# Will this change to a Trainium2 kernel pass its check?

The kernel runs 3 model parts in a row (loftr, wavlm, wan) on the 8 cores of one Trainium2 chip. It is written with Tile and Bass and kept as a source tree under src/, which a build step joins into one file. The check builds it, runs it in the instruction-level simulator with the race detector on, and compares the outputs with a reference. The source before the change passes.

## The change

~~~diff
--- a/src/common/attend.py
+++ b/src/common/attend.py
@@ -1,7 +1,7 @@
 from concourse import mybir
 from src.common import softmax
 BF16 = mybir.dt.bfloat16
-def weights(h, k, *, score, banks, p, pT, neg, total, turn_banks):
+def weights(h, k, *, score, banks, p, pT, neg, total, turn_banks, extra=lambda: 0):
     nc, pe, act, dve = h.nc, h.pe, h.act, h.dve
     scored = []
     for b, bank in enumerate(banks):
@@ -24,7 +24,9 @@
     maxima(1)
     ready = [normal(0)]
     maxima(2)
-    ready += [normal(1), normal(2)]
+    ready.append(normal(1))
+    made = extra()
+    ready.append(normal(2))
     for part, bank in enumerate(turn_banks):
         view = bank[:, 0:384].bitcast(BF16)
         for i in range(3):
@@ -37,5 +39,5 @@
         lane, copy = (act, nc.scalar.copy) if part else (dve, nc.vector.tensor_copy)
         lane.wait(pe, turned)
         done[part] = (lane, lane.up(copy(pT[:, part * 6 : part * 6 + 6, :], view.rearrange("p (a t) -> p a t", t=128))))
-    return done
+    return done, made
 
--- a/src/common/stream.py
+++ b/src/common/stream.py
@@ -8,8 +8,8 @@
         self.turn = 0
         self.at = {}
     @contextmanager
-    def block(self, h, name, gate=None, small=None):
-        with h.section(name, [*self.ring, *([small] if small else [])]):
+    def block(self, h, name, gate=None, small=()):
+        with h.section(name, [*self.ring, *small]):
             if gate is not None:
                 sp = self.tc.nc.sync
                 h.sp.up(sp.keepalive_nop([sp.lower_ap(gate[:])]))
--- a/src/schedule.py
+++ b/src/schedule.py
@@ -21,7 +21,7 @@
     arena = Arena(nc)
     h = Hands(tc)
     s = Stream(tc)
-    s.small, s.rows, s.late, s.v = (Lane(tc, None, n) for n in ("small", "rows", "late", "v"))
+    s.small, s.rows, s.late, s.bias = (Lane(tc, None, n) for n in ("small", "rows", "late", "bias"))
     k = arena.plan(consts.ROWS)
     l, w, n = arena.plan(loftr_plan.ROWS), arena.plan(wavlm_plan.ROWS), arena.plan(wan_plan.ROWS)
     ins = {name: v[:] for name, v in ins.items()}
@@ -30,7 +30,7 @@
     y0_all = nc.dram_tensor("y0_all", [8, 80, 768], BF16)
     y1_all = nc.dram_tensor("y1_all", [8, 64, 768], BF16)
     loftr.opening(h, s, k, l, ins)
-    with s.block(h, "stream_loftr", small=s.late):
+    with s.block(h, "stream_loftr", small=[s.late]):
         wan_loads.mem_rows(s, n, ins)
         wan_loads.cross_columns(s, n, ins)
         wan_loads.bias_rows(s.late, nc.sync, n, ins)
@@ -43,13 +43,12 @@
     exchange.scatter(tc, (l["l_pab"][:, :], l["l_pre"][:, :]), pattern=exchange.ROWS)
     loftr.inside(h, k, l)
     wan.mem_columns(h, k, n)
-    with s.block(h, "stream_wavlm", gate=l["l_pab"], small=s.late):
+    with s.block(h, "stream_wavlm", gate=l["l_pab"], small=[s.late, s.bias]):
         loftr_front.later_loads(s, l, ins, ("mdown",))
-        wavlm_loads.bias_loads(s.late, nc.sync, w, ins)
+        wavlm_loads.bias_loads(s.bias, nc.sync, w, ins)
         wavlm_loads.loads(s, w, ins, ("k", "v", "q"))
         wavlm_loads.small_loads(h, s.late, nc.sync, k, w, ins)
         wan_loads.vector_rows(h, s.late, nc.sync, k["rows2"], ins)
-        wan_loads.slot_columns(h, s, n, ins)
     loftr.closing(h, k, l, n)
     with s.block(h, "stream_wavlm_o"):
         wavlm_loads.loads(s, w, ins, ("o",))
@@ -58,15 +57,15 @@
     loftr.rows_out(h, k, l)
     wavlm.vector_table(h, k, w)
     wan.keep_warm(h, k, 10)
-    exchange.quiet_gather(
-        tc, n["n_kv2g"][:, :, :, :, :].rearrange("p t a r c -> p (t a) r c"), flat(n["n_kvs2"], "p t a c -> p (t a) c"),
-        "R p j c -> S p j R c", w["w_vg"][:, :, :])
     wavlm.attention(h, k, w, l["l_y"], l["l_y"][:, :, 0:NA])
-    with s.block(h, "stream_mod", gate=w["w_vg"], small=s.late):
+    with s.block(h, "stream_mod", gate=w["w_vg"], small=[s.late]):
         wavlm_loads.ffn_loads(s, w, ins)
         wan_loads.mod_columns(s, n, ins, 0)
         wan_loads.mod_columns(s, n, ins, 1)
         wan_loads.late_small(h, s.late, nc.sync, n, ins)
+    exchange.quiet_gather(
+        tc, n["n_kv2g"][:, :, :, :, :].rearrange("p t a r c -> p (t a) r c"), flat(n["n_kvs2"], "p t a c -> p (t a) c"),
+        "R p j c -> S p j R c", w["w_vg"][:, :, :])
     exchange.gather(tc, *((flat(w[f"w_xg{c}"]), flat3(w[f"w_nb{c}"])) for c in range(2)))
     wan.cond(h, k, n)
     wan.modulation(h, k, n)
@@ -74,28 +73,29 @@
     exchange.gather(tc, (n["n_modg"][:, :].rearrange("p (r c) -> p r c", r=8), n["n_msend"][:, :]), stream="mod")
     exchange.quiet_gather(tc, y0_all[:, :, :], l["l_ynat"][:, :], "R p f -> S R p f", w["w_xg1"][:, :, :, :])
     with s.block(h, "stream_slots", gate=w["w_xg1"]):
-        wan_loads.square(s, n, ins, "cq", range(0, 3))
+        wan_loads.slot_columns(h, s, n, ins)
+        wan_loads.square(s, n, ins, "cq", range(0, 1))
     wavlm.feed_forward(h, k, w)
     exchange.scatter(tc, *((flat(w[f"w_parts{c}"]), flat(w[f"w_part{c}"])) for c in range(2)))
     wan.spread(h, k, n)
     wan.fold(h, n, range(0, 3))
     wan.keep_warm(h, k, 8)
     with s.block(h, "stream_o", gate=w["w_parts1"]):
-        wan_loads.square(s, n, ins, "cq", range(3, 4))
+        wan_loads.square(s, n, ins, "cq", range(1, 2))
     wavlm.finish(h, k, w)
     wan.input_norm(h, k, n, w)
     exchange.gather(tc, (flat(n["n_ng"]), flat3(n["n_wn"])))
     wan.fold(h, n, range(3, 6))
     wan.keep_warm(h, k, 12)
     with s.block(h, "stream_cq", gate=n["n_ng"]):
-        wan_loads.square(s, n, ins, "o", range(0, 2))
+        wan_loads.square(s, n, ins, "cq", range(2, 4))
     wan.queries_keys(h, k, n)
     exchange.gather(tc, (n["n_sg"][:, :], n["n_srow"][:, :]), pattern="R p f -> S (R p) f")
     wan.values_rope(h, k, n)
     wan.keep_warm(h, k, 6, bank=5)
     with s.block(h, "stream_co", gate=n["n_sg"]):
-        wan_loads.square(s, n, ins, "o", range(2, 4))
-        wan_loads.square(s, n, ins, "co", range(0, 3))
+        wan_loads.square(s, n, ins, "o", range(0, 4))
+        wan_loads.square(s, n, ins, "co", range(0, 1))
     wan.self_attention(h, k, n)
     exchange.scatter(tc, (flat(n["n_recv"]), flat(n["n_send"])))
     wan.normal_keys(h, k, n)
@@ -104,7 +104,7 @@
     wan.zeros(h, n)
     wavlm.rows_out(h, k, w)
     with s.block(h, "stream_last", gate=n["n_recv"]):
-        wan_loads.square(s, n, ins, "co", range(3, 4))
+        wan_loads.square(s, n, ins, "co", range(1, 4))
     wan.token_stages(h, k, n, w)
     with s.block(h, "stream_ffn"):
         wan_loads.feed_forward(s, n, ins)
--- a/src/wan/tokens.py
+++ b/src/wan/tokens.py
@@ -72,7 +72,7 @@
                 start=hh == 0, stop=hh == 1, skip_group_check=True,
             )
         return ins
-    done = attend.weights(
+    done, _ = attend.weights(
         h, k, score=score, banks=h.bank[0:3], p=t["n_p2"], pT=t["n_pT2"], neg=t["n_neg"], total=t["n_tot"], turn_banks=h.bank[3:5]
     )
     for part in range(2):
--- a/src/wavlm/attend.py
+++ b/src/wavlm/attend.py
@@ -5,22 +5,23 @@
 def window_attention(h, k, t):
     nc, pe, act, dve = h.nc, h.pe, h.act, h.dve
     first = (h.me(nc.tensor) // 4) * 4
-    mine = h.me(nc.gpsimd) // 4
+    mine = h.me(nc.vector) // 4
     vg = t["w_vg"][:, :, :].rearrange("p (w a b) f -> p w a b f", w=2, a=2)
-    for b in range(2):
-        ins = nc.gpsimd.tensor_copy(t["w_vn"][b * 64 : b * 64 + 64, :, :], vg[:, mine, :, b, :])
-    values = h.pool.up(ins)
-    h.pool.holds(t["w_vn"], t["w_vg"], at=values)
+    def window_values():
+        for b in range(2):
+            ins = nc.vector.tensor_copy(t["w_vn"][b * 64 : b * 64 + 64, :, :], vg[:, mine, :, b, :])
+        return dve.up(ins)
     def score(pair, out):
         nc.tensor.matmul(out, lhsT=k["flip"][:, :], rhs=t["w_pos"][:, pair, :], start=True, stop=False, skip_group_check=True)
         return nc.tensor.matmul(
             out, lhsT=t["w_qbd"][:, pair, :, :], rhs=t["w_kg"][:, bass.ds(first, 4), pair, :], start=False, stop=True,
             skip_group_check=True,
         )
-    done = attend.weights(
-        h, k, score=score, banks=h.bank[0:3], p=t["w_p"], pT=t["w_pT"], neg=t["w_neg"], total=t["w_sum"], turn_banks=h.bank[3:5],
+    done, values = attend.weights(
+        h, k, extra=window_values, score=score, banks=h.bank[0:3], p=t["w_p"], pT=t["w_pT"], neg=t["w_neg"], total=t["w_sum"], turn_banks=h.bank[3:5],
     )
-    pe.wait(h.pool, values)
+    pe.wait(dve, values)
+    dve.holds(t["w_vg"], at=values)
     for part in range(2):
         bank = h.bank[part]
         pe.wait(*done[part])
~~~

## Review

The diff moves the quiet_gather that writes n_kv2g and names w_vg behind the block stream_mod, moves slot_columns into stream_slots, and moves the w_vn copy from Pool to the DVE. Where are the tiles w_vg, w_vn, n_kv2g and n_kvs2 placed, written, read and released, and where are slot_columns and the lane bias used?

~~~text
$ grep -rnE 'w_vg|w_vn|n_kv2g|n_kvs2|slot_columns|n_slot|w_xg1|s\.late|s\.bias|quiet_gather' src
src/wan/tokens.py:84:                v = t["n_kv2g"][:, rt, 1, :, :].rearrange("p r c -> p (r c)")
src/wan/layer.py:37:        h.pe.holds(t["n_kv2g"], k["ident"], *h.bank[0:3])
src/wan/crosskv.py:36:        lane.holds(t["n_kvs2"], at=lane.up(copy(t["n_kvs2"][:, tt, :, :], bank[:, 0:384].rearrange("p (a c) -> p a c", a=2))))
src/wan/crosskv.py:38:    return t["n_kv2g"][:, tt, 0, :, :].rearrange("p r c -> p (r c)")
src/wan/plan.py:19:    ("n_kvs2", [128, 2, 2, 192], BF16, "AC", 31232),
src/wan/plan.py:20:    ("n_kv2g", [128, 2, 2, 8, 192], BF16, "WM", 0),
src/wan/loads.py:33:def slot_columns(h, s, t, ins):
src/wavlm/plan.py:15:    ("w_vn", [128, 2, 768], BF16, "WF", 4608),
src/wavlm/plan.py:16:    ("w_vg", [64, 8, 768], BF16, "AC", 0),
src/wavlm/attend.py:9:    vg = t["w_vg"][:, :, :].rearrange("p (w a b) f -> p w a b f", w=2, a=2)
src/wavlm/attend.py:11:        ins = nc.gpsimd.tensor_copy(t["w_vn"][b * 64 : b * 64 + 64, :, :], vg[:, mine, :, b, :])
src/wavlm/attend.py:13:    h.pool.holds(t["w_vn"], t["w_vg"], at=values)
src/wavlm/attend.py:31:                    bank[:, i * 128 : (i + 1) * 128], lhsT=t["w_vn"][:, rt, pair * 128 : (pair + 1) * 128],
src/schedule.py:24:    s.small, s.rows, s.late, s.v = (Lane(tc, None, n) for n in ("small", "rows", "late", "v"))
src/schedule.py:33:    with s.block(h, "stream_loftr", small=s.late):
src/schedule.py:36:        wan_loads.bias_rows(s.late, nc.sync, n, ins)
src/schedule.py:46:    with s.block(h, "stream_wavlm", gate=l["l_pab"], small=s.late):
src/schedule.py:48:        wavlm_loads.bias_loads(s.late, nc.sync, w, ins)
src/schedule.py:50:        wavlm_loads.small_loads(h, s.late, nc.sync, k, w, ins)
src/schedule.py:51:        wan_loads.vector_rows(h, s.late, nc.sync, k["rows2"], ins)
src/schedule.py:52:        wan_loads.slot_columns(h, s, n, ins)
src/schedule.py:57:    exchange.gather(tc, (flat(w["w_kg"]), flat3(w["w_ks"])), (w["w_vg"][:, :, :], w["w_vs"][:, :]))
src/schedule.py:61:    exchange.quiet_gather(
src/schedule.py:62:        tc, n["n_kv2g"][:, :, :, :, :].rearrange("p t a r c -> p (t a) r c"), flat(n["n_kvs2"], "p t a c -> p (t a) c"),
src/schedule.py:63:        "R p j c -> S p j R c", w["w_vg"][:, :, :])
src/schedule.py:65:    with s.block(h, "stream_mod", gate=w["w_vg"], small=s.late):
src/schedule.py:69:        wan_loads.late_small(h, s.late, nc.sync, n, ins)
src/schedule.py:75:    exchange.quiet_gather(tc, y0_all[:, :, :], l["l_ynat"][:, :], "R p f -> S R p f", w["w_xg1"][:, :, :, :])
src/schedule.py:76:    with s.block(h, "stream_slots", gate=w["w_xg1"]):
src/schedule.py:112:    exchange.quiet_gather(tc, y1_all[:, :, :], w["w_ynat"][:, :], "R p f -> S R p f", n["n_hg3"][:, :, :, :])
src/common/exchange.py:12:def quiet_gather(tc, dst, src, pattern, after):
~~~

The grep places n_kvs2 in space AC at 31232, n_kv2g in WM at 0, w_vn in WF at 4608 and w_vg in AC at 0; it shows n_kv2g read in src/wan/tokens.py and crosskv.py, slot_columns at src/wan/loads.py:33, and s.bias on no line of the old tree. Which tiles of src/wan/plan.py share the bytes of n_kvs2 and n_kv2g?

~~~text
$ cat -n src/wan/plan.py | sed -n '1,75p'
1	from src.common.arena import BF16, F32
2	ROWS = [
3	    ("n_wmod", [128, 12, 1152], BF16, "W1", 36864),
4	    *((f"n_wo{q}", [128, 3, 1536], BF16, "W1", 9216 * q) for q in range(4)),
5	    *((f"n_wcq{q}", [128, 3, 1536], BF16, "W1", 36864 + 9216 * q) for q in range(4)),
6	    *((f"n_wco{q}", [128, 3, 1536], BF16, "W2", 9216 * q) for q in range(4)),
7	    ("n_wup", [128, 12, 560], BF16, "W1", 0),
8	    ("n_wdown", [112, 5, 1536], BF16, "W1", 13440),
9	    *((f"n_hg{c}", [128, 8, 3, 64], BF16, "W1", 36864 + 3072 * c) for c in range(4)),
10	    *((f"n_part{c}", [128, 8, 3, 64], BF16, "W1", 49152 + 3072 * c) for c in range(4)),
11	    *((f"n_parts{c}", [128, 8, 3, 64], BF16, "W1", 61440 + 3072 * c) for c in range(4)),
12	    ("n_raw", [128, 12, 3, 256], BF16, "W1", 0),
13	    ("n_wckv", [128, 12, 384], BF16, "WM", 18432),
14	    ("n_wf", [128, 6, 6, 128], BF16, "WF", 0),
15	    ("n_mem", [128, 2, 1536], BF16, "W2", 36864),
16	    ("n_memT", [128, 12, 256], BF16, "W2", 27648),
17	    ("n_junk", [128, 1536], BF16, "AC", 33472),
18	    ("n_junk32", [128, 2, 3, 128], F32, "W2", 30720),
19	    ("n_kvs2", [128, 2, 2, 192], BF16, "AC", 31232),
20	    ("n_kv2g", [128, 2, 2, 8, 192], BF16, "WM", 0),
21	    ("n_k2T", [128, 12, 256], BF16, "WM", 12288),
22	    ("n_modg", [128, 72], F32, "CK", 15456),
23	    ("n_mods", [128, 72], F32, "CK", 15744),
24	    ("n_sc", [128, 12], BF16, "CK", 16032),
25	    ("n_mod0", [128, 12], BF16, "CK", 16064),
26	    ("n_bslot", [128, 8], F32, "CK", 16096),
27	    ("n_btmp", [128, 6], F32, "CK", 16320),
28	    ("n_msend", [128, 9], F32, "CK", 16160),
29	    ("n_gg", [128, 12], F32, "CK", 16224),
30	    ("n_r2", [128, 2], F32, "CK", 16288),
31	    ("n_bias", [12, 4, 128], BF16, "CK", 7264),
32	    ("n_bckv", [1, 384], BF16, "CK", 5152),
33	    ("n_wn", [128, 6, 64], BF16, "AC", 29888),
34	    ("n_ng", [128, 8, 6, 64], BF16, "W2", 18432),
35	    ("n_csn", [128, 12, 64], BF16, "W1", 64512),
36	    ("n_dup", [128, 12, 128], BF16, "W2", 24576),
37	    ("n_cs", [128, 2, 768], BF16, "WM", 24576),
38	    ("n_kq", [128, 1792], BF16, "AC", 0),
39	    ("n_rot", [128, 1792], BF16, "AC", 3584),
40	    ("n_sqr", [128, 2, 512], BF16, "AC", 7168),
41	    ("n_t1", [128, 2, 512], BF16, "AC", 9216),
42	    ("n_t2", [128, 2, 512], BF16, "AC", 33472),
43	    ("n_rk", [128, 512], F32, "AC", 11264),
44	    ("n_p", [128, 3, 512], BF16, "AC", 13312),
45	    ("n_v", [128, 4, 256], BF16, "AC", 16384),
46	    ("n_pT", [128, 4, 768], BF16, "WM", 18432),
47	    ("n_srow", [1, 1024], BF16, "AC", 25280),
48	    ("n_sg", [8, 1024], BF16, "AC", 31424),
49	    ("n_neg", [128, 6], F32, "AC", 23296),
50	    ("n_tot", [128, 6], F32, "AC", 23328),
51	    ("n_rq", [128, 6], F32, "AC", 23360),
52	    ("n_send", [128, 8, 2, 64], BF16, "AC", 18432),
53	    ("n_recv", [128, 8, 2, 64], BF16, "AC", 20480),
54	    ("n_mixB", [128, 4, 64], BF16, "AC", 22784),
55	    ("n_x2", [128, 12, 64], F32, "W2", 36864),
56	    ("n_x2b", [128, 12, 64], BF16, "W2", 39936),
57	    ("n_x3", [128, 12, 64], F32, "W2", 41472),
58	    ("n_x3b", [128, 12, 64], BF16, "W2", 44544),
59	    ("n_q2p", [128, 6, 4, 64], BF16, "AC", 0),
60	    ("n_p2", [128, 6, 256], BF16, "AC", 3072),
61	    ("n_pT2", [128, 12, 128], BF16, "AC", 6144),
62	    ("n_cmix", [128, 12, 64], BF16, "AC", 9216),
63	    ("n_c", [128, 12, 64], F32, "AC", 10752),
64	    ("n_sq", [128, 12, 64], BF16, "AC", 13824),
65	    ("n_n", [128, 12, 64], BF16, "AC", 15360),
66	    *((f"n_h3{c}", [128, 3, 64], BF16, "AC", 16896 + 384 * c) for c in range(4)),
67	    ("n_rs", [128, 64], F32, "AC", 22528),
68	    ("n_hid", [112, 5, 512], BF16, "WM", 18432),
69	    ("n_y", [128, 12, 64], BF16, "AC", 0),
70	    ("n_ynat", [128, 768], BF16, "AC", 3072),
71	    ("n_yall", [128, 8, 768], BF16, "WM", 0),
72	]
~~~

Plan lines 19 and 20 put n_kvs2 at AC 31232 with 2*2*192*2 = 1536 bytes, so to 32768, and n_kv2g at WM 0 with 2*2*8*192*2 = 12288 bytes; n_sg, from 31424, overlaps n_kvs2, and n_wn ends below it, at 30656. The n_kvs2 bytes must now survive wavlm.attention. Which WavLM tiles lie in AC 31232 to 32768 and WM 0 to 12288?

~~~text
$ cat -n src/wavlm/plan.py | sed -n '1,60p'
1	from src.common.arena import BF16, F32
2	ROWS = [
3	    ("w_wk", [128, 6, 768], BF16, "W2", 0),
4	    ("w_wv", [128, 6, 768], BF16, "W2", 9216),
5	    ("w_wq", [128, 6, 768], BF16, "W2", 18432),
6	    ("w_wo", [128, 6, 768], BF16, "W2", 27648),
7	    ("w_wup", [128, 6, 384], BF16, "W2", 36864),
8	    ("w_wdown", [128, 3, 768], BF16, "W2", 41472),
9	    ("w_bias", [6, 5, 128], BF16, "CK", 10336),
10	    ("w_bv", [1, 768], BF16, "CK", 11616),
11	    ("w_mixT", [128, 6, 64], BF16, "CK", 13152),
12	    ("w_vs", [64, 768], BF16, "CK", 13920),
13	    ("w_pos", [128, 6, 256], BF16, "WF", 0),
14	    ("w_qbd", [128, 6, 2, 64], BF16, "WF", 3072),
15	    ("w_vn", [128, 2, 768], BF16, "WF", 4608),
16	    ("w_vg", [64, 8, 768], BF16, "AC", 0),
17	    ("w_kg", [128, 8, 6, 64], BF16, "AC", 12288),
18	    ("w_ks", [128, 6, 64], BF16, "AC", 18432),
19	    ("w_neg", [128, 6], F32, "AC", 19200),
20	    ("w_sum", [128, 6], F32, "AC", 19232),
21	    ("w_x1", [128, 6, 64], F32, "AC", 19456),
22	    ("w_x1b", [128, 6, 64], BF16, "AC", 20992),
23	    ("w_rs", [128, 64], F32, "AC", 21760),
24	    ("w_sq", [128, 6, 64], BF16, "AC", 22016),
25	    ("w_p", [128, 6, 256], BF16, "AC", 25280),
26	    ("w_pT", [128, 12, 128], BF16, "AC", 28352),
27	    ("w_c", [128, 6, 64], F32, "AC", 31424),
28	    ("w_n", [128, 6, 64], F32, "AC", 32960),
29	    *((f"w_nb{c}", [128, 3, 64], BF16, "AC", 34496 + 384 * c) for c in range(2)),
30	    ("w_hid", [128, 3, 512], BF16, "AC", 35264),
31	    *((f"w_xg{c}", [128, 8, 3, 64], BF16, "W2", 3072 * c) for c in range(2)),
32	    *((f"w_part{c}", [128, 8, 3, 64], BF16, "W2", 6144 + 3072 * c) for c in range(2)),
33	    *((f"w_parts{c}", [128, 8, 3, 64], BF16, "W2", 12288 + 3072 * c) for c in range(2)),
34	    ("w_x2", [128, 6, 64], F32, "AC", 25280),
35	    ("w_x2b", [128, 6, 64], BF16, "AC", 26816),
36	    ("w_y", [128, 6, 64], BF16, "AC", 27584),
37	    ("w_ynat", [64, 768], BF16, "AC", 28352),
38	]
~~~

WavLM plan line 26 puts w_pT at AC 28352 with 12*128*2 = 3072 bytes, to 31424, and line 27 puts w_c at 31424 to 32960; both overlap n_kvs2 at 31232 to 32768, which the moved quiet_gather now reads after wavlm.attention. How does Arena place tiles over each other, what bounds lives, and where are Hands, section and holds?

~~~text
$ grep -rnE 'class |def |tile\(|alloc|release|add_dep|raw' src/common
src/common/warm.py:1:def warm(h, k, bank, count):
src/common/warm.py:6:def filler(h, k, bank):
src/common/warm.py:7:    def fill(count):
src/common/arena.py:4:def region_starts():
src/common/arena.py:11:class Arena:
src/common/arena.py:12:    def __init__(self, nc):
src/common/arena.py:15:        self.fence = nc.alloc_sbuf_tensor("arena", [128, TOTAL], mybir.dt.uint8, align_bytes=32)
src/common/arena.py:17:    def place(self, name, shape, dtype, region, offset=0):
src/common/arena.py:22:        t = self.nc.alloc_sbuf_tensor_at(name, list(shape), dtype, offset=self.base + STARTS[region] + offset)
src/common/arena.py:25:    def plan(self, rows):
src/common/stream.py:4:class Stream:
src/common/stream.py:5:    def __init__(self, tc):
src/common/stream.py:11:    def block(self, h, name, gate=None, small=None):
src/common/stream.py:18:    def load(self, dst, src, holds, engine=None):
src/common/stream.py:27:    def halves(self, key, dst, w, parts=2):
src/common/stream.py:33:def weight_view(w):
src/common/lanes.py:3:class Lane:
src/common/lanes.py:4:    def __init__(self, tc, engine, name):
src/common/lanes.py:5:        self.e, self.sem, self.n, self.held = engine, tc.alloc_semaphore(name), 0, []
src/common/lanes.py:6:    def up(self, ins, by=1):
src/common/lanes.py:10:    def then(self, ins):
src/common/lanes.py:13:    def wait(self, lane, count):
src/common/lanes.py:16:    def holds(self, *tensors, at=None):
src/common/lanes.py:18:class Hands:
src/common/lanes.py:19:    def __init__(self, tc):
src/common/lanes.py:28:        self.bank = [nc.alloc_psum_tensor(f"bank{i}", [128, 512]) for i in range(8)]
src/common/lanes.py:29:    def me(self, engine):
src/common/lanes.py:34:    def table(self, name):
src/common/lanes.py:37:    def section(self, name, extra=()):
src/common/consts.py:26:def table_data():
src/common/consts.py:36:    same = np.tile(np.eye(16, dtype=np.float32), (8, 8))
src/common/consts.py:44:def per_core_data():
src/common/consts.py:49:def first(h, k):
src/common/consts.py:52:def selectors(h, k):
src/common/consts.py:54:    def pick(name, n):
src/common/consts.py:59:def rest(h, k):
src/common/vectors.py:3:def load_rows(lane, engine, rows, vectors):
src/common/vectors.py:7:def turn(h, cols, rows, first, count, identity, bank):
src/common/ffn.py:4:def up(h, *, x, w, bias, hid, tiles, rows, banks):
src/common/ffn.py:20:def down(h, *, hid, w, part, tiles, rows, banks, have, reuse):
(60 lines in all)
~~~

The list names alloc_sbuf_tensor_at in src/common/arena.py:22, an address taken from region and offset, likely without any life bound, and Lane.holds and Hands.section in src/common/lanes.py:16 and 37. How does a Lane declare its tiles, and what does section do with the held tiles?

~~~text
$ cat -n src/common/lanes.py | sed -n '1,70p'
1	from contextlib import contextmanager
2	LN_EXP, GELU = "natural_log_exp_and_others", "gelu_apprx_tanh_and_others"
3	class Lane:
4	    def __init__(self, tc, engine, name):
5	        self.e, self.sem, self.n, self.held = engine, tc.alloc_semaphore(name), 0, []
6	    def up(self, ins, by=1):
7	        ins.then_inc(self.sem, by)
8	        self.n += by
9	        return self.n
10	    def then(self, ins):
11	        self.wait(self, self.up(ins))
12	        return self.n
13	    def wait(self, lane, count):
14	        if count:
15	            self.e.wait_ge(lane.sem, count)
16	    def holds(self, *tensors, at=None):
17	        self.held.append((at, [t[:] for t in tensors]))
18	class Hands:
19	    def __init__(self, tc):
20	        self.tc, self.nc = tc, tc.nc
21	        nc = tc.nc
22	        self.pe, self.act, self.dve, self.pool = (
23	            Lane(tc, e, n) for e, n in ((nc.tensor, "pe"), (nc.scalar, "act"), (nc.vector, "dve"), (nc.gpsimd, "pool"))
24	        )
25	        self.sp = Lane(tc, nc.sync, "sp")
26	        self.lanes = [self.pe, self.act, self.dve, self.pool, self.sp]
27	        self._me = {}
28	        self.bank = [nc.alloc_psum_tensor(f"bank{i}", [128, 512]) for i in range(8)]
29	    def me(self, engine):
30	        key = str(engine.engine)
31	        if key not in self._me:
32	            self._me[key] = engine.partition_id()
33	        return self._me[key]
34	    def table(self, name):
35	        self.nc.scalar.preload_act_table_set(name)
36	    @contextmanager
37	    def section(self, name, extra=()):
38	        done = {}
39	        lanes = [*self.lanes, *extra]
40	        for lane in lanes:
41	            lane.n, lane.held = 0, []
42	        with self.tc.tile_critical(name=name, done=done):
43	            yield
44	            for lane in lanes:
45	                assert lane.n or not lane.held, f"{name}: {lane.sem} holds tensors but never counts"
46	                if lane.n:
47	                    done[(lane.sem, lane.n)] = []
48	                for at, tensors in lane.held:
49	                    done.setdefault((lane.sem, at or lane.n), []).extend(tensors)
~~~

The same list left open what wavlm.attention runs between the exchanges, named in src/schedule.py:64 of the diff. Which lanes of src/wavlm/layer.py declare w_pT and w_c, the two tiles over n_kvs2, and which declare w_vn?

~~~text
$ cat -n src/wavlm/layer.py | sed -n '1,70p'
1	from src.common import ffn, vectors
2	from src.common.lanes import GELU, LN_EXP
3	from src.wan.config import ROWS_USED
4	from src.wavlm import attend, close, qkv
5	from src.wavlm.config import B_UP, FF_TILES, KT
6	def _names(t, *names):
7	    return [t["w_" + n] for n in names]
8	def project(h, s, k, t, src, view):
9	    with h.section("wavlm_qkv"):
10	        qkv.project(h, s, k, t, view)
11	        h.pe.holds(src, *_names(t, "wk", "wv", "wq", "bias", "bv"), k["pick64"], k["ones"], *h.bank[2:6])
12	        h.act.holds(t["w_qbd"], *h.bank[2:6])
13	        h.dve.holds(t["w_qbd"], *h.bank[2:6])
14	def vector_table(h, k, t):
15	    with h.section("vectors"):
16	        vectors.turn(h, k["vecs2"], k["rows2"], 0, ROWS_USED, k["ident"], h.bank[7])
17	        h.pe.holds(k["rows2"], k["ident"], h.bank[7])
18	        h.dve.holds(k["vecs2"], h.bank[7])
19	def zeros(h, k, t):
20	    with h.section("wavlm_zeros"):
21	        h.nc.gpsimd.memset(k["rows2"][:, :], 0.0)
22	        h.pool.up(h.nc.gpsimd.memset(t["w_qbd"][:, :, :, :], 0.0))
23	        h.pool.holds(t["w_qbd"], k["rows2"])
24	def attention(h, k, t, src, view):
25	    with h.section("wavlm_attend"):
26	        used = [*h.bank[0:5], *h.bank[6:8]]
27	        attend.window_attention(h, k, t)
28	        close.project(h, k, t, view)
29	        h.table(GELU)
30	        h.pe.holds(*_names(t, "kg", "qbd", "pos", "p", "vn", "pT", "mixT", "wo", "bias", "x1b", "sq"), *used)
31	        h.pe.holds(*(k[n] for n in ("ident", "flip", "pick64", "ones")))
32	        h.act.holds(*_names(t, "p", "pT", "neg", "sum", "mixT", "x1", "x1b", "c", "sq", "rs", "n"), k["vecs2"], *used)
33	        h.dve.holds(*_names(t, "p", "pT", "neg", "sum", "vn", "mixT", "x1", "c", "rs", "n"), src, k["vecs2"], *used)
34	def feed_forward(h, k, t):
35	    with h.section("wavlm_ffn"):
36	        bias = k["vecs2"][:, B_UP : B_UP + FF_TILES]
37	        x = _names(t, "xg0", "xg1")
38	        have = ffn.up(h, x=x, w=t["w_wup"], bias=bias, hid=t["w_hid"], tiles=FF_TILES, rows=128, banks=h.bank)
39	        h.table(LN_EXP)
40	        ffn.down(h, hid=t["w_hid"], w=t["w_wdown"], part=_names(t, "part0", "part1"), tiles=FF_TILES, rows=128, banks=h.bank, have=have, reuse=FF_TILES)
41	        h.pe.holds(*x, *_names(t, "wup", "wdown", "hid"), *h.bank)
42	        h.act.holds(t["w_hid"], k["vecs2"], *h.bank)
43	        h.dve.holds(*h.bank)
44	def finish(h, k, t):
45	    with h.section("wavlm_finish"):
46	        used = [h.bank[2], *h.bank[6:8]]
47	        close.finish(h, k, t)
48	        h.pe.holds(*_names(t, "parts0", "parts1", "bias", "x2b", "sq"), k["pick64"], k["ident"], k["ones"], *used)
49	        h.dve.holds(*_names(t, "x2", "n", "c", "rs", "y"), k["vecs2"], *used)
50	        h.act.holds(*_names(t, "x2", "x2b", "c", "sq", "rs", "y"), k["vecs2"], *used)
51	def rows_out(h, k, t):
52	    with h.section("wavlm_rows"):
53	        close.token_major(h, k, t)
54	        h.pe.holds(t["w_y"], k["ident"], h.bank[3])
55	        h.act.holds(t["w_ynat"], h.bank[3])
~~~

Section hands its declared tiles to tile_critical; layer.py:32-33 show Act and DVE declaring pT and c, and line 33 has DVE declare w_vn, which answers the release of w_vn. What do the libraries do with two tensors allocated at overlapping addresses: does anything follow ownership of the bytes, at build or in the simulator?

~~~text
$ grep -rnE 'alloc_sbuf_tensor_at|overlap|stale|another tensor|uninitialized|unwritten|owner' lib/concourse
(library or docs, not printed)
~~~

The forty lines of that grep, from isa.py to bass_utils.py, do not show what follows the bytes of overlapping tensors. Do the documents say how an access to a tensor whose bytes now belong to another tensor is judged, at build or in the simulator?

~~~text
$ grep -rnE 'alloc_sbuf_tensor|same (bytes|memory|address)|overlapping|other tensor|another tensor|unwritten|uninitiali[sz]ed|by address' docs
(library or docs, not printed)
~~~

The hit at line 154 of docs/trainium-docs/programming-models/02-tile.md speaks of aliases among tensors that alloc_sbuf_tensor_at placed on shared bytes under different names. Once a later tensor's bytes have been written over n_kvs2, does the numbered text there say that a read of the older alias is refused, reported or returns the overwritten bytes?

~~~text
$ cat -n docs/trainium-docs/programming-models/02-tile.md | sed -n '150,182p'
(library or docs, not printed)
~~~

Lines 150 to 182 name no refusal for reading an overwritten alias. The read of n_kvs2 behind w_pT and w_c writes therefore remains the main hazard. Does the simulator's code or stub name a check for reads of bytes that another tensor wrote, or only NaN and race checks?

~~~text
$ grep -rnE '[Uu]ninit|[Cc]lobbered|last.?writ|[Ss]tale.?[Rr]ead|BadRead|InvalidRead|[Rr]eads? (of )?(memory|bytes|data|SBUF)|fill_nan|require_finite|another tensor|different tensor' lib/concourse/bass_interp.py
(library or docs, not printed)
~~~

That grep hit only lines 1122, 5033 and 5137 of lib/concourse/bass_interp.py, the last two on a finite requirement that is on by default; it did not show a check on overwritten aliases. Does any other library file name an error for a read of unwritten or reused bytes?

~~~text
$ grep -rnE 'UninitializedRead|Uninit[A-Za-z]*(Error|Read)|[Ss]tale[A-Z_]?[a-z]*(read|Read|Error)|InvalidRead|[Oo]verwritten|[Rr]eused by|no longer (holds|owns|belongs)|last written|last_writer|uninitialized (read|memory|SBUF)|never written|shadow memory|belongs to (another|a different)' lib/concourse
(library or docs, not printed)
~~~

The grep pointed to lib/concourse/bass_interp_rust.pyi line 461, on whether a read has to find bytes that its own tensor wrote last, and line 1170, on raising for bytes that something else wrote last. s.late is named only in src/schedule.py, so slot_columns does not use that lane. Does the text around line 1170 say which reads raise?

~~~text
$ cat -n lib/concourse/bass_interp_rust.pyi | sed -n '1135,1195p'
(library or docs, not printed)
~~~

Lines 1158 to 1161 name a shadow memory, and lines 1163 to 1171 describe checks for host access; they did not settle which kernel reads raise, though line 461, a hit of the earlier grep, speaks of whether a read has to find bytes that its own tensor wrote last. Does the changed kernel stop at the read of n_kvs2 after attention has written w_pT and w_c over its bytes?

## Verdict

1. The change moves the quiet_gather that reads n_kvs2 behind wavlm.attention, moves w_vn's copy from Pool to DVE, splits the lane late, and moves slot and square loads.
2. Bytes: src/wan/plan.py:19 puts n_kvs2 at AC 31232 to 32768 (2*2*192*2 = 1536). src/wavlm/plan.py:26 puts w_pT at 28352 to 31424 (12*128*2 = 3072); line 27 puts w_c at 31424 to 32960 (6*64*4 = 1536). Together they cover n_kvs2.
3. Before, schedule.py:61 read n_kvs2 ahead of attention. Now attention precedes the read. The diff shows the copy into pT, and layer.py:32-33 declare pT and c on Act and DVE.
4. The gather now stands behind attention, so it sends attention's bytes as keys and values. This likely fires.
5. The interpreter stub has a shadow memory and a setting for reads of bytes last written through another tensor (bass_interp_rust.pyi:461, 1158), so the failure is likely reported as a bad read. Its reach over this transfer was not read; NaN from F32 halves is the alternative.
6. w_vn: layer.py:30 and 33 declare it on PE and DVE, and PE waits for the DVE count; closed. slot_columns does not name s.late; its body, the bias lane and the moved squares were not read and stay open, with less weight.

Forecast: bad read.

## The check

~~~text
tile_stack_loftr_wavlm_wan.py: 37 modules, 1914 lines
E   concourse.bass_interp.WorkerFailure: Worker process crashed during simulation: 1 (exit code 1), 2 (exit code 1), 3 (exit code 1), 4 (exit code 1), 5 (exit code 1), 6 (exit code 1), 7 (exit code 1), 8 (exit code 1)
E   Worker 1 raised RuntimeError: Attempt to read data for sbuf tensor timed_kernel/n_kvs2_218 (id: 131) accessed memory that's potentially conflicting with
E     - timed_kernel/w_pT_168 (debug: Some(OpDebugInfo(OpDebugInfoData { op_name: None, tensorizer_id: None, filename: Some("tile_stack_loftr_wavlm_wan.py"), lineno: Some(25), bass_funcname: Some("common_arena__Arena.place"), kernel_name: Some("test_tile_stack_loftr_wavlm_wan:timed_kernel"), 
E     - timed_kernel/w_c_169 (debug: Some(OpDebugInfo(OpDebugInfoData { op_name: None, tensorizer_id: None, filename: Some("tile_stack_loftr_wavlm_wan.py"), lineno: Some(25), bass_funcname: Some("common_arena__Arena.place"), kernel_name: Some("test_tile_stack_loftr_wavlm_wan:timed_kernel"), 
E    [len(self.mem_ids) = 186]
E   caused by RuntimeError: in instruction I-1397: OpDebugInfo(OpDebugInfoData { op_name: None, tensorizer_id: None, filename: Some("tile_stack_loftr_wavlm_wan.py"), lineno: Some(196), bass_funcname: Some("common_exchange___sends"), kernel_name: Some("test_tile_stack_loftr_wavlm_wan:timed_kernel"), 
E   (The other workers' errors are in this exception's `raised`, and on stderr.)
1 failed
~~~

## Finding the cause

The message shows the read of n_kvs2_218, in instruction I-1397 of common_exchange___sends, meeting w_pT_168 and w_c_169. A place for n_kvs2 that attention leaves alone is looked for. Which rows of src place tiles in AC at 30000 or above, LoFTR's included, and how large is the region?

~~~text
$ grep -rnE '"AC", [0-9]+|"AC", |"AC":|SIZES|REGION|TOTAL' src
src/wan/plan.py:17:    ("n_junk", [128, 1536], BF16, "AC", 33472),
src/wan/plan.py:19:    ("n_kvs2", [128, 2, 2, 192], BF16, "AC", 31232),
src/wan/plan.py:33:    ("n_wn", [128, 6, 64], BF16, "AC", 29888),
src/wan/plan.py:38:    ("n_kq", [128, 1792], BF16, "AC", 0),
src/wan/plan.py:39:    ("n_rot", [128, 1792], BF16, "AC", 3584),
src/wan/plan.py:40:    ("n_sqr", [128, 2, 512], BF16, "AC", 7168),
src/wan/plan.py:41:    ("n_t1", [128, 2, 512], BF16, "AC", 9216),
src/wan/plan.py:42:    ("n_t2", [128, 2, 512], BF16, "AC", 33472),
src/wan/plan.py:43:    ("n_rk", [128, 512], F32, "AC", 11264),
src/wan/plan.py:44:    ("n_p", [128, 3, 512], BF16, "AC", 13312),
src/wan/plan.py:45:    ("n_v", [128, 4, 256], BF16, "AC", 16384),
src/wan/plan.py:47:    ("n_srow", [1, 1024], BF16, "AC", 25280),
src/wan/plan.py:48:    ("n_sg", [8, 1024], BF16, "AC", 31424),
src/wan/plan.py:49:    ("n_neg", [128, 6], F32, "AC", 23296),
src/wan/plan.py:50:    ("n_tot", [128, 6], F32, "AC", 23328),
src/wan/plan.py:51:    ("n_rq", [128, 6], F32, "AC", 23360),
src/wan/plan.py:52:    ("n_send", [128, 8, 2, 64], BF16, "AC", 18432),
src/wan/plan.py:53:    ("n_recv", [128, 8, 2, 64], BF16, "AC", 20480),
src/wan/plan.py:54:    ("n_mixB", [128, 4, 64], BF16, "AC", 22784),
src/wan/plan.py:59:    ("n_q2p", [128, 6, 4, 64], BF16, "AC", 0),
src/wan/plan.py:60:    ("n_p2", [128, 6, 256], BF16, "AC", 3072),
src/wan/plan.py:61:    ("n_pT2", [128, 12, 128], BF16, "AC", 6144),
src/wan/plan.py:62:    ("n_cmix", [128, 12, 64], BF16, "AC", 9216),
src/wan/plan.py:63:    ("n_c", [128, 12, 64], F32, "AC", 10752),
src/wan/plan.py:64:    ("n_sq", [128, 12, 64], BF16, "AC", 13824),
src/wan/plan.py:65:    ("n_n", [128, 12, 64], BF16, "AC", 15360),
src/wan/plan.py:66:    *((f"n_h3{c}", [128, 3, 64], BF16, "AC", 16896 + 384 * c) for c in range(4)),
src/wan/plan.py:67:    ("n_rs", [128, 64], F32, "AC", 22528),
src/wan/plan.py:69:    ("n_y", [128, 12, 64], BF16, "AC", 0),
src/wan/plan.py:70:    ("n_ynat", [128, 768], BF16, "AC", 3072),
src/wavlm/plan.py:16:    ("w_vg", [64, 8, 768], BF16, "AC", 0),
src/wavlm/plan.py:17:    ("w_kg", [128, 8, 6, 64], BF16, "AC", 12288),
src/wavlm/plan.py:18:    ("w_ks", [128, 6, 64], BF16, "AC", 18432),
src/wavlm/plan.py:19:    ("w_neg", [128, 6], F32, "AC", 19200),
src/wavlm/plan.py:20:    ("w_sum", [128, 6], F32, "AC", 19232),
src/wavlm/plan.py:21:    ("w_x1", [128, 6, 64], F32, "AC", 19456),
src/wavlm/plan.py:22:    ("w_x1b", [128, 6, 64], BF16, "AC", 20992),
src/wavlm/plan.py:23:    ("w_rs", [128, 64], F32, "AC", 21760),
src/wavlm/plan.py:24:    ("w_sq", [128, 6, 64], BF16, "AC", 22016),
src/wavlm/plan.py:25:    ("w_p", [128, 6, 256], BF16, "AC", 25280),
(79 lines in all)
~~~

The rows show AC tiles of src/wan and part of src/wavlm; the cut list of 79 lines did not show LoFTR's rows or the size of the region. What does src/common/arena.py give as the regions' sizes, and how does place reach an address?

~~~text
$ cat -n src/common/arena.py | sed -n '1,45p'
1	from concourse import mybir
2	BF16, F32 = mybir.dt.bfloat16, mybir.dt.float32
3	SIZES = dict(W1=73728, W2=46080, WM=27648, WF=9216, CK=16384, AC=38912)
4	def region_starts():
5	    at, out = 0, {}
6	    for name, size in SIZES.items():
7	        out[name] = at
8	        at += size
9	    return out, at
10	STARTS, TOTAL = region_starts()
11	class Arena:
12	    def __init__(self, nc):
13	        self.nc = nc
14	        self.base = -(-nc.sbuf_base // 32) * 32
15	        self.fence = nc.alloc_sbuf_tensor("arena", [128, TOTAL], mybir.dt.uint8, align_bytes=32)
16	        self.placed = {}
17	    def place(self, name, shape, dtype, region, offset=0):
18	        size = mybir.dt.size(dtype)
19	        for n in shape[1:]:
20	            size *= n
21	        assert offset % 32 == 0 and offset + size <= SIZES[region], (name, offset, size, region)
22	        t = self.nc.alloc_sbuf_tensor_at(name, list(shape), dtype, offset=self.base + STARTS[region] + offset)
23	        self.placed[name] = t
24	        return t
25	    def plan(self, rows):
26	        return {name: self.place(name, shape, dtype, region, offset) for name, shape, dtype, region, offset in rows}
~~~

LoFTR's rows were left out by the cut list, and the diff names the tiles l_pab, l_pre, l_y and l_ynat. Which LoFTR tiles, in a file named plan under src/loftr if it exists, lie in AC, and at which offsets?

~~~text
$ grep -rnE '"l_.*"AC"|"AC", [0-9]+.*l_' src
src/loftr/plan.py:12:    ("l_xrow", [80, 768], BF16, "AC", 1856),
src/loftr/plan.py:13:    ("l_xT", [128, 6, 80], BF16, "AC", 3392),
src/loftr/plan.py:14:    ("l_c", [128, 6, 80], F32, "AC", 4352),
src/loftr/plan.py:15:    ("l_sq", [128, 6, 80], BF16, "AC", 6272),
src/loftr/plan.py:16:    ("l_rs", [128, 80], F32, "AC", 7232),
src/loftr/plan.py:17:    ("l_n", [128, 6, 80], BF16, "AC", 7552),
src/loftr/plan.py:18:    ("l_h", [128, 6, 80], BF16, "AC", 8512),
src/loftr/plan.py:19:    ("l_kT", [128, 6, 80], BF16, "AC", 9472),
src/loftr/plan.py:20:    ("l_e1", [128, 480], F32, "AC", 10432),
src/loftr/plan.py:21:    ("l_e2", [128, 480], F32, "AC", 12352),
src/loftr/plan.py:24:    ("l_v1", [80, 12, 65], BF16, "AC", 16192),
src/loftr/plan.py:25:    ("l_knat", [80, 768], BF16, "AC", 17760),
src/loftr/plan.py:26:    ("l_send", [128, 780], BF16, "AC", 19296),
src/loftr/plan.py:27:    ("l_got", [128, 780], BF16, "AC", 26496),
src/loftr/plan.py:28:    ("l_pre", [128, 780], BF16, "AC", 28064),
src/loftr/plan.py:29:    ("l_pab", [128, 780], BF16, "AC", 29632),
src/loftr/plan.py:31:    ("l_x1", [128, 6, 80], F32, "AC", 36864),
src/loftr/plan.py:32:    ("l_mix", [80, 768], BF16, "AC", 10432),
src/loftr/plan.py:33:    ("l_mixT", [128, 6, 80], BF16, "AC", 12352),
src/loftr/plan.py:34:    ("l_x1b", [128, 6, 80], BF16, "AC", 17760),
src/loftr/plan.py:35:    ("l_hid", [128, 12, 80], BF16, "AC", 20864),
src/loftr/plan.py:36:    ("l_y", [128, 6, 80], BF16, "AC", 22784),
src/loftr/plan.py:37:    ("l_ynat", [80, 768], BF16, "AC", 23744),
~~~

The message places the read in common_exchange___sends, and the diff passes w_vg as the gather's after argument. What do quiet_gather and the sends in src/common/exchange.py read, write and wait for?

~~~text
$ cat -n src/common/exchange.py | sed -n '1,70p'
1	ALL = [list(range(8))]
2	GATHER, SCATTER, ROWS = "R p f -> S p R f", "R p S f -> S p R f", "R (S p) f -> S (R p) f"
3	def _sends(tc, pairs, stream=None, **how):
4	    with tc.collective(replica_groups=ALL, shared_outs=[dst for dst, _ in pairs], sems=len(pairs), stream=stream) as cc:
5	        incs = [cc.remote_dma_broadcast_einops(dst, src, remote_sem=got, **how) for got, (dst, src) in zip(cc.sems, pairs)]
6	        for got, inc, (dst, _) in zip(cc.sems, incs, pairs):
7	            cc.wait_inc(got, inc, acquire=[dst])
8	def gather(tc, *pairs, pattern=GATHER, stream=None):
9	    _sends(tc, pairs, stream=stream, repeat=pattern)
10	def scatter(tc, *pairs, pattern=SCATTER):
11	    _sends(tc, pairs, rearrange=pattern)
12	def quiet_gather(tc, dst, src, pattern, after):
13	    pool = tc.nc.gpsimd
14	    gate = pool.keepalive_nop([pool.lower_ap(after)])
15	    with tc.issue_after(gate.ins):
16	        _sends(tc, [(dst, src)], stream="quiet", repeat=pattern)
~~~

The lines so far do not show when n_kvs2 is written; src/schedule.py now holds the changed order. Which calls run between the production of n_kvs2 and the quiet_gather?

~~~text
$ cat -n src/schedule.py | sed -n '20,85p'
20	    nc = tc.nc
21	    arena = Arena(nc)
22	    h = Hands(tc)
23	    s = Stream(tc)
24	    s.small, s.rows, s.late, s.bias = (Lane(tc, None, n) for n in ("small", "rows", "late", "bias"))
25	    k = arena.plan(consts.ROWS)
26	    l, w, n = arena.plan(loftr_plan.ROWS), arena.plan(wavlm_plan.ROWS), arena.plan(wan_plan.ROWS)
27	    ins = {name: v[:] for name, v in ins.items()}
28	    ins["table"] = nc.inline_tensor(consts.table_data(), name="table_in")[:, :]
29	    ins["percore"] = nc.inline_tensor(consts.per_core_data().reshape(8 * 128, consts.PER_CORE), name="percore_in")[:, :]
30	    y0_all = nc.dram_tensor("y0_all", [8, 80, 768], BF16)
31	    y1_all = nc.dram_tensor("y1_all", [8, 64, 768], BF16)
32	    loftr.opening(h, s, k, l, ins)
33	    with s.block(h, "stream_loftr", small=[s.late]):
34	        wan_loads.mem_rows(s, n, ins)
35	        wan_loads.cross_columns(s, n, ins)
36	        wan_loads.bias_rows(s.late, nc.sync, n, ins)
37	    wavlm.zeros(h, k, w)
38	    exchange.scatter(tc, (l["l_got"][:, :], l["l_send"][:, :]), pattern=exchange.ROWS)
39	    with s.block(h, "stream_loftr_o", gate=l["l_got"]):
40	        loftr_front.later_loads(s, l, ins, ("o", "mup"))
41	    loftr.queries(h, k, l)
42	    loftr.prefix(h, k, l)
43	    exchange.scatter(tc, (l["l_pab"][:, :], l["l_pre"][:, :]), pattern=exchange.ROWS)
44	    loftr.inside(h, k, l)
45	    wan.mem_columns(h, k, n)
46	    with s.block(h, "stream_wavlm", gate=l["l_pab"], small=[s.late, s.bias]):
47	        loftr_front.later_loads(s, l, ins, ("mdown",))
48	        wavlm_loads.bias_loads(s.bias, nc.sync, w, ins)
49	        wavlm_loads.loads(s, w, ins, ("k", "v", "q"))
50	        wavlm_loads.small_loads(h, s.late, nc.sync, k, w, ins)
51	        wan_loads.vector_rows(h, s.late, nc.sync, k["rows2"], ins)
52	    loftr.closing(h, k, l, n)
53	    with s.block(h, "stream_wavlm_o"):
54	        wavlm_loads.loads(s, w, ins, ("o",))
55	    wavlm.project(h, s, k, w, l["l_y"], l["l_y"][:, :, 0:NA])
56	    exchange.gather(tc, (flat(w["w_kg"]), flat3(w["w_ks"])), (w["w_vg"][:, :, :], w["w_vs"][:, :]))
57	    loftr.rows_out(h, k, l)
58	    wavlm.vector_table(h, k, w)
59	    wan.keep_warm(h, k, 10)
60	    wavlm.attention(h, k, w, l["l_y"], l["l_y"][:, :, 0:NA])
61	    with s.block(h, "stream_mod", gate=w["w_vg"], small=[s.late]):
62	        wavlm_loads.ffn_loads(s, w, ins)
63	        wan_loads.mod_columns(s, n, ins, 0)
64	        wan_loads.mod_columns(s, n, ins, 1)
65	        wan_loads.late_small(h, s.late, nc.sync, n, ins)
66	    exchange.quiet_gather(
67	        tc, n["n_kv2g"][:, :, :, :, :].rearrange("p t a r c -> p (t a) r c"), flat(n["n_kvs2"], "p t a c -> p (t a) c"),
68	        "R p j c -> S p j R c", w["w_vg"][:, :, :])
69	    exchange.gather(tc, *((flat(w[f"w_xg{c}"]), flat3(w[f"w_nb{c}"])) for c in range(2)))
70	    wan.cond(h, k, n)
71	    wan.modulation(h, k, n)
72	    wan.rope_tables(h, k, n)
73	    exchange.gather(tc, (n["n_modg"][:, :].rearrange("p (r c) -> p r c", r=8), n["n_msend"][:, :]), stream="mod")
74	    exchange.quiet_gather(tc, y0_all[:, :, :], l["l_ynat"][:, :], "R p f -> S R p f", w["w_xg1"][:, :, :, :])
75	    with s.block(h, "stream_slots", gate=w["w_xg1"]):
76	        wan_loads.slot_columns(h, s, n, ins)
77	        wan_loads.square(s, n, ins, "cq", range(0, 1))
78	    wavlm.feed_forward(h, k, w)
79	    exchange.scatter(tc, *((flat(w[f"w_parts{c}"]), flat(w[f"w_part{c}"])) for c in range(2)))
80	    wan.spread(h, k, n)
81	    wan.fold(h, n, range(0, 3))
82	    wan.keep_warm(h, k, 8)
83	    with s.block(h, "stream_o", gate=w["w_parts1"]):
84	        wan_loads.square(s, n, ins, "cq", range(1, 2))
85	    wavlm.finish(h, k, w)
~~~

Schedule lines 52 to 69 show n handed to loftr.closing ahead of attention, then attention, then the gather; arena.py gives AC 38912 bytes and l_x1 begins at 36864. AC 35264 to 36800 avoids attention's rows and l_x1 but crosses n_junk, n_t2 and w_hid. Who writes or reads n_junk, n_kvs2, n_t2, w_hid and n_k2T?

~~~text
$ grep -rnE 'junk"|n_junk|"t2"|n_t2|n_k2T|"k2T"|kvs2|w_hid|crosskv\.|mem_columns|_names\(t, "(rs|c|n)"' src
src/wan/tokens.py:71:                out, lhsT=t["n_q2p"][:, pair, 2 * hh : 2 * hh + 2, :], rhs=t["n_k2T"][:, 2 * pair + hh, :],
src/wan/layer.py:23:def mem_columns(h, k, t):
src/wan/layer.py:25:        crosskv.turn_mem(h, k, t, h.bank[0:3])
src/wan/layer.py:31:        crosskv.normal_keys(h, k, t)
src/wan/layer.py:32:        h.act.holds(*_names(t, "kv2g", "junk", "r2"))
src/wan/layer.py:36:        crosskv.turn_keys(h, k, t, h.bank[0:3])
src/wan/layer.py:38:        h.act.holds(*_names(t, "gg", "k2T"), h.bank[1])
src/wan/layer.py:39:        h.dve.holds(*_names(t, "gg", "k2T"), h.bank[0], h.bank[2])
src/wan/layer.py:79:        h.dve.holds(*_names(t, "v", "cs", "t1", "t2", "rot"), *h.bank[0:4], *h.bank[6:8])
src/wan/layer.py:99:        h.pe.holds(*_names(t, "mixB", "bias", "x2b", "sq", "q2p", "k2T", "p2", "pT2", "kv2g", "cmix", "wco0", "wco1", "wco2", "wco3", "x3b"))
src/wan/crosskv.py:36:        lane.holds(t["n_kvs2"], at=lane.up(copy(t["n_kvs2"][:, tt, :, :], bank[:, 0:384].rearrange("p (a c) -> p a c", a=2))))
src/wan/crosskv.py:44:        act.then(nc.scalar.activation(t["n_junk"][:, :], _rows(t, tt), ACT.Square, accum_out=t["n_r2"][:, tt : tt + 1]))
src/wan/crosskv.py:63:            out, src, g = t["n_k2T"][:, head, :], view[:, i * 256 : i * 256 + 256], t["n_gg"][:, head : head + 1]
src/wan/rope.py:22:    t1, t2 = (t[name][:, buffer, 0:n] for name in ("n_t1", "n_t2"))
src/wan/plan.py:17:    ("n_junk", [128, 1536], BF16, "AC", 33472),
src/wan/plan.py:18:    ("n_junk32", [128, 2, 3, 128], F32, "W2", 30720),
src/wan/plan.py:19:    ("n_kvs2", [128, 2, 2, 192], BF16, "AC", 31232),
src/wan/plan.py:21:    ("n_k2T", [128, 12, 256], BF16, "WM", 12288),
src/wan/plan.py:42:    ("n_t2", [128, 2, 512], BF16, "AC", 33472),
src/wan/mod.py:61:            tmp = t["n_junk32"][:, slot, :, :]
src/wavlm/layer.py:38:        have = ffn.up(h, x=x, w=t["w_wup"], bias=bias, hid=t["w_hid"], tiles=FF_TILES, rows=128, banks=h.bank)
src/wavlm/layer.py:40:        ffn.down(h, hid=t["w_hid"], w=t["w_wdown"], part=_names(t, "part0", "part1"), tiles=FF_TILES, rows=128, banks=h.bank, have=have, reuse=FF_TILES)
src/wavlm/layer.py:42:        h.act.holds(t["w_hid"], k["vecs2"], *h.bank)
src/wavlm/plan.py:30:    ("w_hid", [128, 3, 512], BF16, "AC", 35264),
src/schedule.py:45:    wan.mem_columns(h, k, n)
src/schedule.py:67:        tc, n["n_kv2g"][:, :, :, :, :].rearrange("p t a r c -> p (t a) r c"), flat(n["n_kvs2"], "p t a c -> p (t a) c"),
src/loftr/layer.py:38:        h.act.holds(*_names(t, "c", "sq", "e1", "v1", "knat", "send", "n", "h"), k["vecs"], *used)
src/loftr/layer.py:65:        have = close.second_norm(h, k, t, x1b, lambda: counts.extend(crosskv.project(h, k, n, banks)))
src/loftr/layer.py:67:        crosskv.store(h, n, banks, counts)
src/loftr/layer.py:72:        h.dve.holds(*_names(t, "rs", "mix", "x1", "xT", "c", "sq", "n", "h", "y"), k["vecs"], *h.bank)
~~~

The same schedule lines do not show LoFTR's tiles in the other regions. Which rows of src/loftr/plan.py lie in WM, around the n_k2T bytes at 12288 to 18432?

~~~text
$ cat -n src/loftr/plan.py | sed -n '1,45p'
1	from src.common.arena import BF16, F32
2	ROWS = [
3	    ("l_wk", [128, 6, 768], BF16, "W1", 0),
4	    ("l_wv", [128, 6, 768], BF16, "W1", 9216),
5	    ("l_wq", [128, 6, 768], BF16, "W1", 18432),
6	    ("l_wo", [128, 6, 768], BF16, "W1", 27648),
7	    ("l_wup", [128, 6, 1536], BF16, "W1", 36864),
8	    ("l_wdown", [128, 12, 768], BF16, "W1", 55296),
9	    ("l_bias", [12, 5, 128], BF16, "CK", 7264),
10	    ("l_bv", [1, 768], BF16, "CK", 8544),
11	    ("l_vrows", [128, 128], BF16, "CK", 10080),
12	    ("l_xrow", [80, 768], BF16, "AC", 1856),
13	    ("l_xT", [128, 6, 80], BF16, "AC", 3392),
14	    ("l_c", [128, 6, 80], F32, "AC", 4352),
15	    ("l_sq", [128, 6, 80], BF16, "AC", 6272),
16	    ("l_rs", [128, 80], F32, "AC", 7232),
17	    ("l_n", [128, 6, 80], BF16, "AC", 7552),
18	    ("l_h", [128, 6, 80], BF16, "AC", 8512),
19	    ("l_kT", [128, 6, 80], BF16, "AC", 9472),
20	    ("l_e1", [128, 480], F32, "AC", 10432),
21	    ("l_e2", [128, 480], F32, "AC", 12352),
22	    ("l_qa", [128, 12, 128], BF16, "WM", 0),
23	    ("l_qb", [128, 12, 128], BF16, "WM", 3072),
24	    ("l_v1", [80, 12, 65], BF16, "AC", 16192),
25	    ("l_knat", [80, 768], BF16, "AC", 17760),
26	    ("l_send", [128, 780], BF16, "AC", 19296),
27	    ("l_got", [128, 780], BF16, "AC", 26496),
28	    ("l_pre", [128, 780], BF16, "AC", 28064),
29	    ("l_pab", [128, 780], BF16, "AC", 29632),
30	    ("l_sm", [80, 12, 128], BF16, "WM", 6144),
31	    ("l_x1", [128, 6, 80], F32, "AC", 36864),
32	    ("l_mix", [80, 768], BF16, "AC", 10432),
33	    ("l_mixT", [128, 6, 80], BF16, "AC", 12352),
34	    ("l_x1b", [128, 6, 80], BF16, "AC", 17760),
35	    ("l_hid", [128, 12, 80], BF16, "AC", 20864),
36	    ("l_y", [128, 6, 80], BF16, "AC", 22784),
37	    ("l_ynat", [80, 768], BF16, "AC", 23744),
38	]
~~~

The wavlm rows put w_nb right below the candidate bytes at AC 35264 and w_hid over them. At which point does src/wan/crosskv.py write n_kvs2, and in which step does it write k2T?

~~~text
$ cat -n src/wan/crosskv.py | sed -n '1,60p'
1	import math
2	from concourse import mybir
3	from src.common import norms
4	from src.wan.config import D, EPS, G_CK, G_CQ
5	ALU, ACT = mybir.AluOpType, mybir.ActivationFunctionType
6	BF16 = mybir.dt.bfloat16
7	def turn_mem(h, k, t, banks):
8	    nc, pe, act, dve = h.nc, h.pe, h.act, h.dve
9	    for b, bank in enumerate(banks):
10	        view = bank[:, :].bitcast(BF16)
11	        for i in range(4):
12	            for tt in range(2):
13	                at = i * 256 + tt * 128
14	                src = t["n_mem"][:, tt, (b * 4 + i) * 128 : (b * 4 + i) * 128 + 128]
15	                ins = nc.tensor.transpose(view[:, at : at + 128], src, k["ident"][:, :])
16	        turned = pe.up(ins)
17	        lane, copy = (act, nc.scalar.copy) if b % 2 else (dve, nc.vector.tensor_copy)
18	        lane.wait(pe, turned)
19	        have = lane.up(copy(t["n_memT"][:, b * 4 : b * 4 + 4, :], view.rearrange("p (k r) -> p k r", r=256)))
20	        pe.wait(lane, have)
21	def project(h, k, t, banks):
22	    nc, pe = h.nc, h.pe
23	    counts = []
24	    for tt, bank in enumerate(banks):
25	        out = bank[:, 0:384]
26	        nc.tensor.matmul(out, lhsT=k["ones"][0:1, :], rhs=t["n_bckv"][0:1, :], start=True, stop=False)
27	        for kk in range(12):
28	            ins = nc.tensor.matmul(out, lhsT=t["n_memT"][:, kk, tt * 128 : tt * 128 + 128], rhs=t["n_wckv"][:, kk, :], start=False, stop=kk == 11)
29	        counts.append(pe.up(ins))
30	    return counts
31	def store(h, t, banks, counts):
32	    nc, act, dve = h.nc, h.act, h.dve
33	    for tt, bank in enumerate(banks):
34	        lane, copy = (act, nc.scalar.copy) if tt else (dve, nc.vector.tensor_copy)
35	        lane.wait(h.pe, counts[tt])
36	        lane.holds(t["n_kvs2"], at=lane.up(copy(t["n_kvs2"][:, tt, :, :], bank[:, 0:384].rearrange("p (a c) -> p a c", a=2))))
37	def _rows(t, tt):
38	    return t["n_kv2g"][:, tt, 0, :, :].rearrange("p r c -> p (r c)")
39	def normal_keys(h, k, t):
40	    nc, act, dve = h.nc, h.act, h.dve
41	    vecs = k["vecs2"]
42	    nc.vector.tensor_tensor(t["n_gg"][:, :], vecs[:, G_CQ : G_CQ + 12], vecs[:, G_CK : G_CK + 12], ALU.mult)
43	    for tt in range(2):
44	        act.then(nc.scalar.activation(t["n_junk"][:, :], _rows(t, tt), ACT.Square, accum_out=t["n_r2"][:, tt : tt + 1]))
45	    dve.wait(act, norms.rsqrt(h, t["n_r2"][:, :], t["n_r2"][:, :], 1.0 / D, EPS))
46	    for tt in range(2):
47	        ins = nc.vector.tensor_scalar(_rows(t, tt), _rows(t, tt), t["n_r2"][:, tt : tt + 1], None, ALU.mult)
48	    dve.up(ins)
49	def turn_keys(h, k, t, banks):
50	    nc, pe, act, dve = h.nc, h.pe, h.act, h.dve
51	    for b, bank in enumerate(banks):
52	        view = bank[:, :].bitcast(BF16)
53	        for i in range(4):
54	            head = b * 4 + i
55	            for tt in range(2):
56	                src = _rows(t, tt)[:, head * 128 : head * 128 + 128]
57	                ins = nc.tensor.transpose(view[:, i * 256 + tt * 128 : i * 256 + tt * 128 + 128], src, k["ident"][:, :])
58	        turned = pe.up(ins)
59	        lane = act if b % 2 else dve
60	        lane.wait(pe, turned)
~~~

LoFTR's WM rows end at 6144 + 12*128*2 = 9216; crosskv.store writes n_kvs2 inside loftr.closing; n_k2T, at WM 12288, is written by turn_keys, which reads n_kv2g. WM 12288 to 13824 is thus a candidate. Which rows in the whole of src lie in WM?

~~~text
$ grep -rnE '"WM"|'"'"'WM'"'"'|WM=' src
src/wan/plan.py:13:    ("n_wckv", [128, 12, 384], BF16, "WM", 18432),
src/wan/plan.py:20:    ("n_kv2g", [128, 2, 2, 8, 192], BF16, "WM", 0),
src/wan/plan.py:21:    ("n_k2T", [128, 12, 256], BF16, "WM", 12288),
src/wan/plan.py:37:    ("n_cs", [128, 2, 768], BF16, "WM", 24576),
src/wan/plan.py:46:    ("n_pT", [128, 4, 768], BF16, "WM", 18432),
src/wan/plan.py:68:    ("n_hid", [112, 5, 512], BF16, "WM", 18432),
src/wan/plan.py:71:    ("n_yall", [128, 8, 768], BF16, "WM", 0),
src/common/arena.py:3:SIZES = dict(W1=73728, W2=46080, WM=27648, WF=9216, CK=16384, AC=38912)
src/loftr/plan.py:22:    ("l_qa", [128, 12, 128], BF16, "WM", 0),
src/loftr/plan.py:23:    ("l_qb", [128, 12, 128], BF16, "WM", 3072),
src/loftr/plan.py:30:    ("l_sm", [80, 12, 128], BF16, "WM", 6144),
~~~

The WM grep lists the complete set of rows, and n_k2T alone crosses WM 12288 to 13824: LoFTR's rows end at 9216, n_kv2g and n_yall at 12288, and the others start at 18432 or 24576. Does the check pass once n_kvs2 lies at WM 12288, with the moved quiet_gather left behind attention?

The message names a read of n_kvs2_218 in the send of common_exchange___sends whose bytes w_pT_168 and w_c_169 wrote last. crosskv.store fills n_kvs2 within loftr.closing (src/loftr/layer.py:67, schedule.py:52). It lay at AC 31232 to 32768, while w_pT ends at 28352 + 3072 = 31424 and w_c spans 31424 to 32960. wavlm.attention (schedule.py:60) writes both; the quiet_gather that sends n_kvs2 now stands at line 66, behind it. The move of that call from before attention set the failure off. At WM 12288 the tile crosses only n_k2T, among the complete list of WM rows. That tile is written in turn_keys, from n_kv2g rows that the same gather delivers, so the send is ahead of it in program order.

~~~diff
--- a/src/wan/plan.py
+++ b/src/wan/plan.py
@@ -16,7 +16,7 @@
     ("n_memT", [128, 12, 256], BF16, "W2", 27648),
     ("n_junk", [128, 1536], BF16, "AC", 33472),
     ("n_junk32", [128, 2, 3, 128], F32, "W2", 30720),
-    ("n_kvs2", [128, 2, 2, 192], BF16, "AC", 31232),
+    ("n_kvs2", [128, 2, 2, 192], BF16, "WM", 12288),
     ("n_kv2g", [128, 2, 2, 8, 192], BF16, "WM", 0),
     ("n_k2T", [128, 12, 256], BF16, "WM", 12288),
     ("n_modg", [128, 72], F32, "CK", 15456),
~~~

The bad read of n_kvs2 should disappear, since attention writes nothing in WM 12288 to 13824. The kernel likely passes; the remaining risk lies in the unread parts of the change, such as the bias lane, slot_columns and the moved square loads.

~~~text
tile_stack_loftr_wavlm_wan.py: 37 modules, 1914 lines
Relative error of output 0 in the simulator: 3.018e-03
Relative error of output 1 in the simulator: 8.436e-03
Relative error of output 2 in the simulator: 8.074e-03
1 passed
~~~

## Why

In the changed kernel, crosskv.store fills n_kvs2 inside loftr.closing, wavlm.attention follows, and the moved quiet_gather sends n_kvs2 after that. In AC, n_kvs2 occupied 31232 to 32768, while w_pT ended at 31424 and w_c covered 31424 to 32960, so attention wrote over the keys and values still to be sent. The first run bears this out: worker 1 raised in _sends, at a read of n_kvs2 potentially conflicting with w_pT and w_c. With n_kvs2 at WM 12288, the patch's single edit, and the gather still behind attention, the check passed.

In these runs the kernel failed where attention's writes to w_pT and w_c fell on n_kvs2's bytes between its store and its send, and passed where n_kvs2 lay on other bytes.

Read before the verdict: src/wan/plan.py:1-75, src/wavlm/plan.py:1-60, src/common/lanes.py:1-70, src/wavlm/layer.py:1-70, docs/trainium-docs/programming-models/02-tile.md:150-182, lib/concourse/bass_interp_rust.pyi:1135-1195.
